# Will this change to a Trainium2 kernel pass its check?

The kernel runs 3 model parts in a row (opt, t5dec, granited) on the 8 cores of one Trainium2 chip. It is written with Tile and Bass and kept as a source tree under src/, which a build step joins into one file. The check builds it, runs it in the instruction-level simulator with the race detector on, and compares the outputs with a reference. The source before the change passes.

## The change

~~~diff
--- a/src/common/consts.py
+++ b/src/common/consts.py
@@ -1,15 +1,17 @@
 from src.common.arena import Memory, need
 from src.common.types import ALU, F32, P
+LATER = "opt.up1"
 TILES = {
     "ident": need([P, P]),
-    "identf": need([P, P], F32),
     "zeros": need([P, 512]),
-    "ones": need([P, 1]),
-    "onesf": need([P, 1], F32),
-    "neghalf": need([P, 2], F32),
     "eps5": need([P, 1], F32),
+    "identf": need([P, P], F32, LATER),
+    "ones": need([P, 1], first=LATER),
+    "onesf": need([P, 1], F32, LATER),
+    "neghalf": need([P, 2], F32, LATER),
+    "eps6": need([P, 1], F32, LATER),
 }
-VALUES = {"zeros": 0.0, "ones": 1.0, "onesf": 1.0, "neghalf": -0.5, "eps5": 1e-5}
+VALUES = {"zeros": 0.0, "ones": 1.0, "onesf": 1.0, "neghalf": -0.5, "eps5": 1e-5, "eps6": 1e-6}
 def identity(nc, out):
     nc.gpsimd.memset(out[:], 0.0)
     nc.gpsimd.affine_select(
--- a/src/granited/mlp.py
+++ b/src/granited/mlp.py
@@ -6,9 +6,9 @@
 def gate_up(g, l, xg, between):
     ps = g.bank("mm", [P, 2, P], F32)
     for c in range(KT):
-        half, row = divmod(c, KT // 2)
+        part, row = divmod(c, KT // 4)
         for q in range(4):
-            out, w = ps[32 * q : 32 * q + 32], g[f"wgu{l}{half}"][:, :, row, q::4]
+            out, w = ps[32 * q : 32 * q + 32], g[f"wgu{l}{part}"][:, :, row, q::4]
             g.nc.tensor.matmul(out, xg[:, c, :], w, start=c == 0, stop=c == KT - 1, skip_group_check=True)
         if c == 7:
             mid = between()
--- a/src/granited/plan.py
+++ b/src/granited/plan.py
@@ -13,9 +13,8 @@
         for name, width in (("wq", OWN), ("wk", HEAD), ("wv", HEAD), ("wo", OWN), ("vc", 4 * HEAD)):
             out[f"{name}{l}"] = need([P, KT, width], BF16, before, f"attn{l}")
         out[f"kc{l}"] = need([P, 64 * HEAD], BF16, f"attn{l - 1}" if l else EARLY, f"mlp{l - 1}" if l else "attn0")
-        for half in range(2):
-            out[f"wgu{l}{half}"] = need([P, 2, KT // 2, HID], BF16, before, f"mlp{l}")
-            out[f"wd{l}{half}"] = need([P, KT, OWN], BF16, f"attn{l}", f"mlp{l}")
+        out |= {f"wgu{l}{n}": need([P, 2, KT // 4, HID], BF16, before, f"mlp{l}") for n in range(4)}
+        out |= {f"wd{l}{n}": need([P, KT, OWN], BF16, f"attn{l}", f"mlp{l}") for n in range(2)}
     return out
 def _sets(slots, tiles, first=None):
     return {name: need(shape, *dtype, first=first, slots=slots) for name, (shape, *dtype) in tiles.items()}
@@ -57,7 +56,7 @@
         for l in range(LAYERS):
             first = [(self.wq, l), (self.wkv, l)] if l else [(self.kc, 0), (self.wkv, 0), (self.wq, 0)]
             units += first + [(self.vc, l), (self.wo, l)]
-            units += [(self.wgu, l, half, which) for half in range(2) for which in range(2)]
+            units += [(self.wgu, l, n) for n in range(4)]
             units += [(self.kc, l + 1)] * (l + 1 < LAYERS) + [(self.wd, l, a) for a in range(2)]
         return [lambda unit=unit, args=args: unit(*args) for unit, *args in units]
     def _tile(self, name):
@@ -80,9 +79,10 @@
         return [self._load(f"vc{l}", self.ins["v_past"][l].rearrange("(b1 b2) o (p c) e -> (b2 o p) b1 (c e)", b2=2, c=4))]
     def wo(self, l):
         return [self._load(f"wo{l}", self.ins["w_o"][l].rearrange("(c p) n -> p c n", p=P))]
-    def wgu(self, l, half, which):
-        src = self._rows(("w_gate", "w_up")[which], l)[:, half * KT // 2 : (half + 1) * KT // 2, :]
-        return [self._load(f"wgu{l}{half}", src, lambda t: t[:, which])]
+    def wgu(self, l, n):
+        rows = slice(n * KT // 4, (n + 1) * KT // 4)
+        part = lambda which: lambda t: t[:, which]
+        return [self._load(f"wgu{l}{n}", self._rows(name, l)[:, rows, :], part(i)) for i, name in enumerate(("w_gate", "w_up"))]
     def wd(self, l, half):
         return [self._load(f"wd{l}{half}", self.ins["w_down"][l].rearrange("(a p c) n -> a p c n", a=2, c=KT)[half])]
 
--- a/src/opt/attention.py
+++ b/src/opt/attention.py
@@ -76,7 +76,7 @@
     arrived, own = spread(s, "o", layer, c, done, list(done.values()), s.res[1][c], prev, traffic)
     e = total(s, "o", layer, c, 0, slice(0, 2), arrived[0], own, s.res[1][c], s.res[0][c][:], s.stat[c][:, 0:1])
     apply, gathered = own_norm(s, 1, layer, c, s.res[0][c], [e, squares(s, layer, c, s.res[0][c], e)], traffic)
-    emit = lambda: nc.vector.tensor_tensor(s.res[0][c][:], s.res[0][c][:], s.bias[:, 2 * layer + 1, :], op=ALU.add)
+    emit = lambda: nc.vector.tensor_tensor(s.res[0][c][:], s.res[0][c][:], s.bias[2 * layer + 1][:], op=ALU.add)
     biased = add(f"x1b.{layer}.{c}", "DVE", 0.42, [apply, s.c_bias[2 * layer + 1]], emit, rank=-20)
     return gathered, biased
 
--- a/src/opt/config.py
+++ b/src/opt/config.py
@@ -8,7 +8,7 @@
 EPS = 1e-05
 PAIRS = CORES // 2
 WARM_UP = 13
-WINDOWS = {("up", 0): (1, 17), ("down", 0): (20, 39), ("qkvo", 1): (48, 53), ("up", 1): (62, 95), ("down", 1): (95, 125), ("next", 1): (125, 150)}
+WINDOWS = {("up", 0): (1, 17), ("down", 0): (20, 39), ("qkvo", 1): (48, 53), ("up", 1): (62, 95), ("down", 1): (95, 125), ("next", 1): (101, 125)}
 LOCAL = 5
 LATE = 0.0
 LANES = 8
--- a/src/opt/layer.py
+++ b/src/opt/layer.py
@@ -14,7 +14,7 @@
         self.res = [per("res0_"), per("res1_")]
         self.k_t, self.v = per("k_t", LAYERS), per("v", LAYERS)
         self.vrow, self.vcol = per("vrow", 2), per("vcol", 2)
-        self.mask, self.bias = self.tile("mask"), self.tile("bias")
+        self.mask, self.bias = self.tile("mask"), per("bias", 2 * LAYERS)
         self.first_gb32, self.own_gb32 = self.tile("first_gb32"), self.tile("own_gb32")
         self.late_loads = []
         self.live = {}
--- a/src/opt/plan.py
+++ b/src/opt/plan.py
@@ -18,13 +18,13 @@
     ("k", 0): Matrix(8, KT, OWN, 8, "attn0", "attn0"),
     ("v", 0): Matrix(16, KT, OWN, 8, "attn0", "attn0"),
     ("o", 0): Matrix(24, 4, D // 2, 2, "attn0", "attn0"),
-    ("up", 0): Matrix(32, KT, HID, 2, "attn0", "mlp0"),
+    ("up", 0): Matrix(32, KT, HID, 1, "attn0", "mlp0"),
     ("down", 0): Matrix(64, KT, D // 2, 1, "mlp0", "mlp0"),
     ("q", 1): Matrix(96, KT, OWN, 4, "mlp0", "attn1"),
     ("k", 1): Matrix(104, KT, OWN, 4, "mlp0", "attn1"),
     ("v", 1): Matrix(112, KT, OWN, 4, "mlp0", "attn1"),
     ("o", 1): Matrix(120, 4, D // 2, 2, "mlp0", "attn1"),
-    ("up", 1): Matrix(0, KT, HID, 2, "mlp0", "up1"),
+    ("up", 1): Matrix(0, KT, HID, 1, "mlp0", "up1"),
     ("down", 1): Matrix(32, KT, D // 2, 1, "attn1", "down1"),
 }
 VROWS = {}
@@ -57,7 +57,7 @@
     **_named("attn0", "attn0", {"first_gb": ([P, 2, KT],), "first_gb32": ([P, 2, KT], F32)}),
     **_named(None, None, {
         **{f"vrow{i}": ([n, P],) for i, n in enumerate(N_VROWS)}, **{f"vcol{i}": ([P, n], F32) for i, n in enumerate(N_VROWS)},
-        "bias": ([P, 4, OWN],), "own_gb": ([P, 6, 2],), "own_gb32": ([P, 6, 2], F32),
+        **{f"bias{i}": ([P, OWN],) for i in range(2 * LAYERS)}, "own_gb": ([P, 6, 2],), "own_gb32": ([P, 6, 2], F32),
         **{f"tot{tag}": ([P, 32], F32) for tag in _norms()}, **{f"sc{tag}": ([P, 2], F32) for tag in _norms()},
     }),
     **_named("attn0", "attn1", {
--- a/src/opt/prompt.py
+++ b/src/opt/prompt.py
@@ -22,7 +22,7 @@
             return s.stream.small(nc.gpsimd, x_own[:], x[rows, bass.ds(s.own_column(), OWN)])
         a = add(f"xown.0.{c}", "POOL", 1.0, (), own, lat=5.0)
         s.late_loads.append(a)
-        emit = lambda c=c, x_own=x_own: nc.vector.tensor_tensor(s.res[1][c][:], x_own[:], s.bias[:, 0, :], op=ALU.add)
+        emit = lambda c=c, x_own=x_own: nc.vector.tensor_tensor(s.res[1][c][:], x_own[:], s.bias[0][:], op=ALU.add)
         s.users["prompt"].append(add(f"xb.0.{c}", "DVE", 0.3, [a, s.c_bias[0]], emit, rank=-20))
         prev.append(s.users["prompt"][-1])
     return h_ready, prev
--- a/src/opt/setup.py
+++ b/src/opt/setup.py
@@ -56,7 +56,7 @@
     s.c_own_gb = add("gb32", "DVE", 0.1, gb, lambda: nc.vector.tensor_copy(s.own_gb32[:], own[:]), rank=-60)
     s.c_bias = []
     for i, (name, layer) in enumerate((("b_o", 0), ("b_down", 0), ("b_o", 1), ("b_down", 1))):
-        load = Load(s.bias, s.bias[:, i, :], ins[name][layer : layer + 1, :].to_broadcast([P, OWN]))
+        load = Load(s.bias[i], s.bias[i][:], ins[name][layer : layer + 1, :].to_broadcast([P, OWN]))
         s.c_bias.append(bulk_load(s, f"bias.{layer}.0.{i}", 0.25, (), lambda load=load: s.stream.issue([load])))
     s.c_vcol = []
     for group in range(2):
--- a/src/opt/stages.py
+++ b/src/opt/stages.py
@@ -37,9 +37,9 @@
                 op.hold = s.plan.named("K.0.0.0")
                 op.deps.append(op.hold)
         if layer:
-            w.load("up", layer, after=s.users["qkvo", 0], window=WINDOWS["up", 1], halves=2)
+            w.load("up", layer, after=s.users["qkvo", 0], window=WINDOWS["up", 1])
         else:
-            w.load("up", 0, window=WINDOWS["up", 0], halves=2)
+            w.load("up", 0, window=WINDOWS["up", 0])
         mixed = [attention(s, layer, c, done, traffic) for c in range(CHUNKS)]
         post = [out_proj(s, w, layer, c, mixed[c], prev[c], traffic) for c in range(CHUNKS)]
         hids = [up(s, w, layer, c, post[c][0], traffic) for c in range(CHUNKS)]
@@ -57,12 +57,13 @@
     for stats in s.stats:
         s.nc.gpsimd.memset(stats[:], 0.0)
     return s
-def run(s, next_sizes):
+def run(s, next_sizes, later):
     with s.exchange.block(SEMS, [*(s.mem[name] for name in RECEIVED), s.next_rows], TURNS) as x:
         setup_consts(s)
         load_vectors(s)
         w = Weights(s)
         add_layers(s, w, Traffic(s.plan, x))
         w.prefetch(next_sizes, [*s.users["down", 0], *s.users["qkvo", 1]], WINDOWS["next", 1])
+        s.plan.add("later", "POOL", 2.0, s.users["qkvo", 1], later, rank=-90)
         s.plan.trace(s.tc)
 
--- a/src/opt/sums.py
+++ b/src/opt/sums.py
@@ -48,7 +48,7 @@
         return finish(s, layer, c, arrived, own, traffic), None
     e = total(s, "d", layer, c, 0, slice(0, 2), arrived[0], own, s.res[0][c], s.res[1][c][:], st[:, 0:1])
     apply, gathered = own_norm(s, 0, layer + 1, c, s.res[1][c], [e, squares(s, layer, c, s.res[1][c], e)], traffic)
-    emit = lambda: nc.vector.tensor_tensor(s.res[1][c][:], s.res[1][c][:], s.bias[:, 2 * layer + 2, :], op=ALU.add)
+    emit = lambda: nc.vector.tensor_tensor(s.res[1][c][:], s.res[1][c][:], s.bias[2 * layer + 2][:], op=ALU.add)
     return gathered, add(f"x2b.{layer}.{c}", "DVE", 0.42, [apply, s.c_bias[2 * layer + 2]], emit, rank=-20)
 def finish(s, layer, c, arrived, own, traffic):
     by_rank = s.h[c][:].rearrange("p s q i f -> p (s q) i f")
--- a/src/opt/weights.py
+++ b/src/opt/weights.py
@@ -29,27 +29,24 @@
             slot, m = divmod(k, n // P)
             return src[bass.ds(self._base(n, slot) + m * P, nk * P), :].rearrange("(m p) f -> p m f", p=P)
         side, q = divmod(k // 2, PAIRS)
-        rows = src[bass.ds(self._base(D // 2, side) + q * OWN, nk // 2 * OWN), :]
+        rows = src[bass.ds(self._base(D // 2, side) + q * OWN, -(-nk // 2) * OWN), :]
+        if nk == 1:
+            return rows.rearrange("(p i) f -> p i f", i=2)[:, k % 2 : k % 2 + 1, :]
         return rows.rearrange("(q p i) f -> p q i f", p=P, i=2)
-    def _issue(self, key, layer, k, part):
+    def _issue(self, key, layer, k):
         nk = MATRICES[key, layer].per_load
-        at = key, layer, k // nk
-        if at not in self.tiles:
-            self.tiles[at] = self.s.tile(f"{key}{layer}_{k}")
-        dst, src = self.tiles[at][part], self._source(key, layer, k, nk)[part]
-        if len(src.shape) == 4:
-            dst = dst.rearrange("p (q i) f -> p q i f", i=2)
-        return self.s.stream.issue([Load(self.tiles[at], dst, src)])
-    def load(self, key, layer, after=(), window=None, halves=1):
+        t = self.tiles[key, layer, k // nk] = self.s.tile(f"{key}{layer}_{k}")
+        src = self._source(key, layer, k, nk)
+        dst = t[:] if len(src.shape) == 3 else t[:].rearrange("p (q i) f -> p q i f", i=2)
+        return self.s.stream.issue([Load(t, dst, src)])
+    def load(self, key, layer, after=(), window=None):
         m = MATRICES[key, layer]
-        time = P * m.per_load * m.cols * 2 / halves / (290e3 if window else 240e3)
-        pieces = [(k, half) for k in range(0, m.tiles, m.per_load) for half in range(halves)]
+        time = P * m.per_load * m.cols * 2 / (290e3 if window else 240e3)
         self.loaded[key, layer] = []
-        for n, (k, half) in enumerate(pieces):
-            part = slice(half * P // halves, (half + 1) * P // halves)
-            emit = lambda k=k, part=part: self._issue(key, layer, k, part)
-            hold = [self._milestone(window[0] + (window[1] - window[0]) * n / len(pieces))] if window else []
-            name, lane = f"{key}.{layer}.0.{k}.{half}", "slow" if window else "lane"
+        for k in range(0, m.tiles, m.per_load):
+            emit = lambda k=k: self._issue(key, layer, k)
+            hold = [self._milestone(window[0] + (window[1] - window[0]) * k / m.tiles)] if window else []
+            name, lane = f"{key}.{layer}.0.{k}", "slow" if window else "lane"
             self.loaded[key, layer].append(bulk_load(self.s, name, time, [*after, *hold], emit, lane))
     def prefetch(self, sizes, after, window):
         for n, size in enumerate(sizes):
--- a/src/schedule.py
+++ b/src/schedule.py
@@ -1,4 +1,5 @@
 from src.common.kernel import Kernel
+from src.common.stream import RING
 from src.granited import plan as granited_plan
 from src.granited import stages as granited
 from src.granited.config import BATCH
@@ -8,6 +9,7 @@
 from src.t5dec import plan as t5dec_plan
 from src.t5dec import stages as t5dec
 from src.t5dec.layer import T5dec
+EARLY_UNITS = 5
 PLANS = {
     "opt": (opt_plan.STAGES, opt_plan.TILES, opt_plan.BANKS),
     "t5dec": (t5dec_plan.STAGES, t5dec_plan.TILES, t5dec_plan.BANKS),
@@ -20,9 +22,11 @@
         s = opt.setup(k, outs[0], t.tile("x"))
         units, sizes = t5dec_plan.first_units(t)
         k.stream.give(units)
-        opt.run(s, sizes)
+        opt.run(s, sizes[:EARLY_UNITS], later=lambda: t5dec.prepare(t))
         rows = g.tile("x_nat")[0:BATCH, :]
         with k.exchange.block(t5dec_plan.SEMS, [*t5dec.received(t), g["x_nat"]]):
+            k.stream.depth = RING
+            k.stream.advance(len(units) - EARLY_UNITS)
             t5dec.attend(t)
             t5dec.feed_forward(t)
             granited.prepare(g)
--- a/src/t5dec/plan.py
+++ b/src/t5dec/plan.py
@@ -1,29 +1,32 @@
 from src.common.arena import need
+from src.common.consts import LATER
 from src.common.stream import Load
 from src.common.types import BF16, CORES, D, F32, KT, P
 from src.t5dec.config import C, DESC_BUSY, DESC_FREE, FL, HALF, HL, KF, OWN_TILES, RT, S, T
 STAGES = ("self", "units", "cross", "ffn")
 BANKS = {}
 SEMS = 22
-EARLY = "opt.down1"
+EARLY = "opt.up1"
 def _stages(first, last, tiles):
     return {name: need(shape, *dtype, first=first, last=last) for name, (shape, *dtype) in tiles.items()}
-def _weights(last, names, at):
-    return {name: need([P, KT, C], BF16, EARLY, last, at + 8 * n) for n, name in enumerate(names)}
+def _weights(first, last, names, at):
+    return {name: need([P, KT, C], BF16, first, last, at + 8 * n) for n, name in enumerate(names)}
 TILES = {
-    **_weights("self", ("wq", "wk", "wv"), 64),
-    **{f"mem{n}": need([P, D], BF16, EARLY, "units", at) for n, at in enumerate((88, 92, 96, 100))},
-    **_weights("units", ("wck",), 104),
-    **_weights("cross", ("wcv",), 112),
-    **_weights("units", ("wo",), 120),
-    **_weights("cross", ("wcq",), 0),
+    **_weights(EARLY, "self", ("wq", "wk", "wv"), 64),
+    **{f"mem{n}": need([P, D], BF16, EARLY, "units", 88 + 4 * n) for n in range(2)},
     "g_a_row": need([1, D], BF16, EARLY, "self"),
-    "g_c_row": need([1, C], BF16, EARLY, "units"),
-    "g_m_row": need([1, C], BF16, EARLY, "units"),
+    **{f"mem{n}": need([P, D], BF16, "self", "units", 88 + 4 * n) for n in range(2, OWN_TILES)},
+    **_weights("self", "units", ("wck",), 104),
+    **_weights("self", "cross", ("wcv",), 112),
+    **_weights("self", "units", ("wo",), 120),
+    **_weights("self", "cross", ("wcq",), 0),
+    "g_c_row": need([1, C], BF16, "self", "units"),
+    "g_m_row": need([1, C], BF16, "self", "units"),
     "x": need([P, D], BF16, "opt.attn0", "self"),
+    "mask": need([P, 2, P], BF16, LATER, "self"),
     **_stages("self", "self", {
-        "mask": ([P, 2, P],), "g_a": ([P, KT], F32),
-        **{f"{name}": ([P, 1], F32) for name in ("ssq1", "rs1_ms", "rs1", "scale1")}, "rsb1": ([P, T], F32),
+        "g_a": ([P, KT], F32),
+        **{f"{name}": ([P, 1], F32) for name in ("ssq1", "rs1", "scale1")}, "rsb1": ([P, T], F32),
         "qsT": ([P, 2, T],), "ksT": ([P, 2, T],), "vs": ([P, C],),
         "ss_bias": ([P, HL], F32), "ss_sum": ([P, HL], F32), "ss_p": ([P, HL, P],), "ss_pT": ([P, HL, T],),
         "ss_rinv": ([P, HL], F32), "ss_rb": ([P, HL, 32], F32), "ss_rq": ([P, T], F32),
--- a/src/t5dec/self_attention.py
+++ b/src/t5dec/self_attention.py
@@ -2,14 +2,15 @@
 from src.common.consts import causal
 from src.common.evacuate import evacuate
 from src.common.exchange import SPREAD
-from src.common.norms import square_sums
+from src.common.norms import root_exp, root_log, square_sums
 from src.common.softmax import exp_rows, max_bias
 from src.common.transpose import turn
-from src.common.types import ALU, BF16, F32, HEAD, KT, P
+from src.common.types import ALU, BF16, D, F32, HEAD, KT, P
 from src.t5dec.config import C, HL, MASKED, T, WARM_K, WARM_Q, WARM_S, WARM_START, WARM_V, WARM_X
 from src.t5dec.layer import flat
-from src.t5dec.scales import broadcast_tokens, gains, inv_rms
+from src.t5dec.scales import broadcast_tokens, gains
 def prepare(st):
+    st.const.make("identf", "ones", "onesf", "neghalf", "eps6")
     mask = st.tile("mask")
     for n in range(2):
         causal(st.nc, mask[:, n, :], MASKED)
@@ -45,7 +46,9 @@
         gain = st["g_a"][:, ks].unsqueeze(2).broadcast_to([P, 8, T])
         st.nc.vector.tensor_tensor(out=hT[:, ks, :], in0=ps[:], in1=gain, op=ALU.mult)
 def x_scales(st, bank):
-    rs = inv_rms(st, "rs1", st["ssq1"][:])
+    rs = st.tile("rs1")
+    root_log(st.nc, rs[:], st["ssq1"][:], st.const["eps6"][:], 1.0 / D)
+    root_exp(st.nc, rs[:])
     evacuate(st.nc, "DVE", st.tile("scale1")[:], rs[:], scale=0.125)
     broadcast_tokens(st, rs, bank, st.tile("rsb1")[:])
 def qk(st, name, w, bank, scaled=False):
--- a/src/t5dec/stages.py
+++ b/src/t5dec/stages.py
@@ -1,4 +1,3 @@
-from src.common.stream import RING
 from src.t5dec.config import OWN_TILES, UNITS_B
 from src.t5dec.cross import cross_attention, cross_project
 from src.t5dec.ffn import down_project, hidden
@@ -12,9 +11,6 @@
     return [st.tile(name) for name in (*RECEIVED, *(f"memT{n + OWN_TILES}" for n in range(OWN_TILES)))]
 def attend(st):
     x = st.exchange
-    st.stream.depth = RING
-    st.const.make("zeros", "ident", "identf", "ones", "onesf", "neghalf")
-    prepare(st)
     own_columns(st)
     self_attention(st)
     st.stream.issue(second_loads(st))
~~~

## Review

The diff changes weight and bias tiles in src/opt/plan.py: per_load of "up" falls from 2 to 1 and the bias tile splits into four. Starting from those hunks, this look asks which slots, first and last stages the opt tiles and weights declare, and how STAGES and slots are listed there.

~~~text
$ cat -n src/opt/plan.py | sed -n '1,80p'
1	from typing import NamedTuple
2	from src.common.arena import need
3	from src.common.types import BF16, CORES, D, F32, KT, OWN, P
4	from src.opt.config import CHUNKS, HID, HT, LAYERS, LOCAL, PAIRS, T
5	STAGES = ("attn0", "mlp0", "attn1", "up1", "down1")
6	BANKS = {"acc": (0, 5), "s": (5, 2), "t": (7, 1)}
7	ROTATING = {"sm": 3, "p": 4, "pt": 2, "yp": 2}
8	SEMS = 45
9	class Matrix(NamedTuple):
10	    at: int
11	    tiles: int
12	    cols: int
13	    per_load: int
14	    first: str
15	    last: str
16	MATRICES = {
17	    ("q", 0): Matrix(0, KT, OWN, 8, "attn0", "attn0"),
18	    ("k", 0): Matrix(8, KT, OWN, 8, "attn0", "attn0"),
19	    ("v", 0): Matrix(16, KT, OWN, 8, "attn0", "attn0"),
20	    ("o", 0): Matrix(24, 4, D // 2, 2, "attn0", "attn0"),
21	    ("up", 0): Matrix(32, KT, HID, 2, "attn0", "mlp0"),
22	    ("down", 0): Matrix(64, KT, D // 2, 1, "mlp0", "mlp0"),
23	    ("q", 1): Matrix(96, KT, OWN, 4, "mlp0", "attn1"),
24	    ("k", 1): Matrix(104, KT, OWN, 4, "mlp0", "attn1"),
25	    ("v", 1): Matrix(112, KT, OWN, 4, "mlp0", "attn1"),
26	    ("o", 1): Matrix(120, 4, D // 2, 2, "mlp0", "attn1"),
27	    ("up", 1): Matrix(0, KT, HID, 2, "mlp0", "up1"),
28	    ("down", 1): Matrix(32, KT, D // 2, 1, "attn1", "down1"),
29	}
30	VROWS = {}
31	N_VROWS = [0, 0]
32	for _group, _name, _rows in ((0, "b_q", 2), (0, "b_k", 2), (1, "b_v", 2), (1, "b_up", HT)):
33	    VROWS[_name] = (_group, N_VROWS[_group], _rows)
34	    N_VROWS[_group] += _rows * LAYERS
35	OWN_NORMS = ((1, 0), (0, 1), (1, 1))
36	def _weights():
37	    out = {}
38	    for (key, layer), m in MATRICES.items():
39	        for k in range(0, m.tiles, m.per_load):
40	            at = m.at + 2 * k * m.cols / 1024
41	            out[f"{key}{layer}_{k}"] = need([P, m.per_load, m.cols], BF16, m.first, m.last, at)
42	    return out
43	def _chunks(first, last, tiles, n=CHUNKS):
44	    return {f"{name}{i}": need(shape, *dtype, first=first, last=last) for name, (shape, *dtype) in tiles.items() for i in range(n)}
45	def _named(first, last, tiles):
46	    return {name: need(shape, *dtype, first=first, last=last) for name, (shape, *dtype) in tiles.items()}
47	def _norms():
48	    return [f"{kind}{layer}{c}" for kind, layer in OWN_NORMS for c in range(CHUNKS)]
49	def _heads():
50	    return [f"{layer}.{c}.{j}" for layer in range(LAYERS) for c in range(CHUNKS) for j in range(2)]
51	TILES = {
52	    **_weights(),
53	    **{f"x_full{c}": need([P, D], BF16, "attn0", "attn0", (64, 100, 104)[c]) for c in range(CHUNKS)},
54	    **{f"x_norm{c}": need([P, D], BF16, "attn0", "attn0", 108 + 4 * c) for c in range(CHUNKS)},
55	    **{f"x_own{c}": need([P, OWN], BF16, "attn0", "attn0", 120 + c / 2) for c in range(CHUNKS)},
56	    **_chunks("attn0", "attn0", {"bn": ([P, 4, 6], F32), "mv": ([P, 2], F32), "rstd": ([P, 1], F32)}),
57	    **_named("attn0", "attn0", {"first_gb": ([P, 2, KT],), "first_gb32": ([P, 2, KT], F32)}),
58	    **_named(None, None, {
59	        **{f"vrow{i}": ([n, P],) for i, n in enumerate(N_VROWS)}, **{f"vcol{i}": ([P, n], F32) for i, n in enumerate(N_VROWS)},
60	        "bias": ([P, 4, OWN],), "own_gb": ([P, 6, 2],), "own_gb32": ([P, 6, 2], F32),
61	        **{f"tot{tag}": ([P, 32], F32) for tag in _norms()}, **{f"sc{tag}": ([P, 2], F32) for tag in _norms()},
62	    }),
63	    **_named("attn0", "attn1", {
64	        "mask": ([P, T], F32), **{f"{name}{tag}": ([P, 2], F32) for tag in _heads() for name in ("nmin", "rsum")},
65	    }),
66	    **_chunks(None, None, {
67	        "h": ([P, 2, PAIRS, 2, P],), "m": ([P, 3, 2, P],), "hid": ([P, 2, HT, P],), "stats": ([P, CORES, 32], F32),
68	    }),
69	    **_chunks("attn0", "attn1", {"mix": ([P, 2, 2, P],)}),
70	    **_chunks(None, None, {
71	        "stat": ([P, 32], F32), "stat_t": ([P, 32], F32), "h_src": ([P, 2, P],), "xn": ([P, OWN],),
72	        "res0_": ([P, OWN], F32), "res1_": ([P, OWN], F32),
73	    }),
74	    **_chunks("attn0", "attn1", {"q_t": ([P, 2, P],)}),
75	    **_chunks("attn0", "attn1", {"k_t": ([P, 2, T],), "v": ([P, CHUNKS, OWN],)}, LAYERS),
76	    "sm": need([P, T], F32, "attn0", "attn1", slots=ROTATING["sm"]),
77	    "p": need([P, T], BF16, "attn0", "attn1", slots=ROTATING["p"]),
78	    "pt": need([P, 2, CHUNKS, P], BF16, "attn0", "attn1", slots=ROTATING["pt"]),
79	    "yp": need([P, PAIRS, 2, P], slots=ROTATING["yp"]),
80	}
~~~

The lists show fixed offsets per weight, mask and softmax tiles ending at attn1, and ("up", 1) placed from 0 onward; besides the weights, lines 53-57, 63-65, 69 and 74-78 give the stage-bounded tiles. need comes from src/common/arena.py by line 2. This look asks how the arena places tiles with and without an offset, how stages bound sharing, and what happens to tiles when memory runs out.

~~~text
$ cat -n src/common/arena.py | sed -n '1,75p'
1	import math
2	from typing import NamedTuple
3	from concourse import mybir
4	from src.common.types import BF16, F32
5	KIB = 1024
6	CAPACITY = 207 * KIB
7	ALIGN = 32
8	BANK = 2 * KIB
9	BANKS = 8
10	class Need(NamedTuple):
11	    shape: tuple
12	    dtype: object
13	    first: str | None
14	    last: str | None
15	    at: float | None
16	    slots: int
17	def need(shape, dtype=BF16, first=None, last=None, at=None, slots=1):
18	    return Need(tuple(shape), dtype, first, last, at, slots)
19	def slot_bytes(shape, dtype):
20	    return -(-math.prod(shape[1:]) * mybir.dt.size(dtype) // ALIGN) * ALIGN
21	def place(needs, stages):
22	    at, taken = {}, []
23	    size = {name: n.slots * slot_bytes(n.shape, n.dtype) for name, (_, _, n) in needs.items()}
24	    for name in sorted(needs, key=lambda name: (needs[name][2].at is None, -size[name])):
25	        first, last, n = needs[name]
26	        lo, hi = stages.index(first), stages.index(last)
27	        assert lo <= hi, name
28	        busy = sorted((a, b, other) for a, b, f, l, other in taken if f <= hi and lo <= l)
29	        if n.at is None:
30	            spot = 0
31	            for a, b, _ in busy:
32	                if spot + size[name] <= a:
33	                    break
34	                spot = max(spot, b)
35	        else:
36	            spot = int(n.at * KIB)
37	            clash = [other for a, b, other in busy if a < spot + size[name] and spot < b]
38	            assert not clash, f"{name} is pinned onto {clash}"
39	        assert spot + size[name] <= CAPACITY, f"no bytes left for {name}"
40	        at[name] = spot
41	        taken.append((spot, spot + size[name], lo, hi, name))
42	    return at
43	class Arena:
44	    def __init__(self, tc, layers):
45	        stages = [f"{layer}.{stage}" for layer, (own, _, _) in layers.items() for stage in own]
46	        self.needs, self.sets = {}, {}
47	        for layer, (own, needs, sets) in layers.items():
48	            for name, n in needs.items():
49	                ends = (n.first or (own or stages)[0], n.last or (own or stages)[-1])
50	                first, last = (s if "." in s else f"{layer}.{s}" for s in ends)
51	                self.needs[f"{layer}.{name}"] = (first, last, n)
52	            self.sets |= {f"{layer}.{name}": banks for name, banks in sets.items()}
53	        self.at = place(self.needs, stages)
54	        self.sbuf = tc.tile_pool(name="arena", bufs=1)
55	        self.psum = tc.psum_pool(name="banks", bufs=1)
56	    def __enter__(self):
57	        self.sbuf_pool, self.psum_pool = self.sbuf.__enter__(), self.psum.__enter__()
58	        return self
59	    def __exit__(self, *args):
60	        self.psum.__exit__(*args)
61	        self.sbuf.__exit__(*args)
62	class Memory:
63	    def __init__(self, arena, layer):
64	        self.arena, self.layer, self.tiles = arena, layer, {}
65	    def tile(self, name, shape=None):
66	        key = f"{self.layer}.{name}"
67	        n = self.arena.needs[key][2]
68	        shape = list(shape or n.shape)
69	        assert slot_bytes(shape, n.dtype) <= slot_bytes(n.shape, n.dtype), name
70	        how = dict(tag=key, bufs=n.slots) if n.slots > 1 else {}
71	        self.tiles[name] = self.arena.sbuf_pool.tile(shape, n.dtype, name=name, offset=self.arena.at[key], **how)
72	        return self.tiles[name]
73	    def bank(self, where, shape, dtype=F32, name=None):
74	        if isinstance(where, int):
75	            return self.arena.psum_pool.tile(list(shape), dtype, name=name or f"bank{where}", offset=BANK * where)
~~~

place() lets tiles share bytes only when stage ranges are disjoint, and sbuf tiles are allocated when tile() is called. The diff adds later after s.users["qkvo", 1] at rank -90 in src/opt/stages.py. Does that file show which operations that list holds?

~~~text
$ cat -n src/opt/stages.py | sed -n '1,70p'
1	from src.opt.attention import attention, out_proj
2	from src.opt.config import CHUNKS, LANES, LAYERS, PAIRS, SLOW_LOADS, WINDOWS
3	from src.opt.layer import Opt
4	from src.opt.mlp import down, up
5	from src.opt.plan import BANKS, RECEIVED, ROTATING, SEMS, TURNS
6	from src.opt.prompt import prompt
7	from src.opt.qkv import qkv
8	from src.opt.scheduler import Plan
9	from src.opt.setup import load_vectors, setup_consts
10	from src.opt.sums import combine
11	from src.opt.traffic import Traffic
12	from src.opt.weights import Weights
13	from src.common.types import P
14	def store(s, c, n, arrived):
15	    rows = s.out[c * P : (c + 1) * P, :]
16	    if c == 0:
17	        dst, src = (t.rearrange("t (b f) -> t b f", b=2) for t in (rows, s.next_rows[:]))
18	    else:
19	        dst = rows.rearrange("t (b q i f) -> t i q b f", b=2, q=PAIRS, i=2)[:, n]
20	        src = s.h[c][:].rearrange("p s (q b) i f -> p (s q) b i f", b=2)[:, :, :, n]
21	    part = lambda t, b: t[:, b] if c == 0 else t[:, :, b]
22	    emit = lambda: [q.dma_start(out=part(dst, b), in_=part(src, b)) for b, q in enumerate((s.nc.sync, s.nc.scalar))]
23	    s.plan.add(f"store.1.{c}.{n}", "SP", 0.6, [arrived], emit, lat=2.0)
24	def add_layers(s, w, traffic):
25	    h_ready, prev = prompt(s)
26	    for key in "qkvo":
27	        w.load(key, 0)
28	    for layer in range(LAYERS):
29	        if layer:
30	            start, end = WINDOWS["qkvo", 1]
31	            for n, key in enumerate("qkvo"):
32	                window = [start + (end - start) * k / 4 for k in (n, n + 1)]
33	                w.load(key, layer, after=s.users["prompt"], window=window)
34	        done = [qkv(s, w, layer, c, h_ready[c]) for c in range(CHUNKS)]
35	        if layer == 0:
36	            for op in s.late_loads:
37	                op.hold = s.plan.named("K.0.0.0")
38	                op.deps.append(op.hold)
39	        if layer:
40	            w.load("up", layer, after=s.users["qkvo", 0], window=WINDOWS["up", 1], halves=2)
41	        else:
42	            w.load("up", 0, window=WINDOWS["up", 0], halves=2)
43	        mixed = [attention(s, layer, c, done, traffic) for c in range(CHUNKS)]
44	        post = [out_proj(s, w, layer, c, mixed[c], prev[c], traffic) for c in range(CHUNKS)]
45	        hids = [up(s, w, layer, c, post[c][0], traffic) for c in range(CHUNKS)]
46	        w.load("down", layer, after=s.users["up", 0] if layer else s.users["prompt"], window=WINDOWS["down", layer])
47	        parts = [down(s, w, layer, c, hids[c], post[c][1], traffic) for c in range(CHUNKS)]
48	        sums = [combine(s, layer, c, *parts[c], traffic) for c in range(CHUNKS)]
49	        h_ready, prev = [gathered for gathered, _ in sums], [biased for _, biased in sums]
50	    for c in range(CHUNKS):
51	        for n, arrived in enumerate(sums[c][0]):
52	            store(s, c, n, arrived)
53	def setup(k, out, next_rows):
54	    slots = ROTATING | {name: banks for name, (_, banks) in BANKS.items()} | {"s": 1, "lane": LANES, "slow": SLOW_LOADS}
55	    s = Opt(k, out, Plan(slots), next_rows)
56	    k.stream.depth = LANES
57	    for stats in s.stats:
58	        s.nc.gpsimd.memset(stats[:], 0.0)
59	    return s
60	def run(s, next_sizes):
61	    with s.exchange.block(SEMS, [*(s.mem[name] for name in RECEIVED), s.next_rows], TURNS) as x:
62	        setup_consts(s)
63	        load_vectors(s)
64	        w = Weights(s)
65	        add_layers(s, w, Traffic(s.plan, x))
66	        w.prefetch(next_sizes, [*s.users["down", 0], *s.users["qkvo", 1]], WINDOWS["next", 1])
67	        s.plan.trace(s.tc)
~~~

The diff touches line 79 of src/opt/attention.py, and s.users["qkvo", 1] may be filled there, which the lines of plan.py and arena.py did not show. The question is which attention operations feed that list, and which of them read mask, sm, p, pt, mix, q_t, k_t and v, whose stages end at attn1.

~~~text
$ cat -n src/opt/attention.py | sed -n '1,80p'
1	from src.common.evacuate import evacuate
2	from src.common.matmul import accumulate
3	from src.common.softmax import exp_rows, min_of_negated, weigh
4	from src.common.types import ALU, BF16, HEAD, P
5	from src.opt.config import COL, PAIRS, T
6	from src.opt.norm import own_norm, squares
7	from src.opt.sums import spread, total
8	def softmax(s, layer, c, j, r, scores, nmin, rsum):
9	    nc, add, tag, n = s.nc, s.plan.add, f"{layer}.{c}.{j}", (c + 1) * P
10	    mask, one = s.mask[:, T - n :], slice(r, r + 1)
11	    def row_max():
12	        s.live["sm", c, j, r] = sm = s.tile("sm", [P, n])
13	        min_of_negated(nc, nmin[:, one], sm[:], s.live["s", c, j, r][:], mask)
14	    def expo():
15	        s.live["p", c, j, r] = p = s.tile("p", [P, n])
16	        exp_rows(nc, p[:], s.live["sm", c, j, r][:], nmin[:, one], -1.0, rsum[:, one])
17	    def norm():
18	        p = s.live["p", c, j, r]
19	        weigh(nc, p[:], p[:], rsum[:, one], rsum[:, one])
20	    release = [(scores, "s")] if r == 1 else ()
21	    b = add(f"max.{tag}.{r}", "DVE", 0.08 + n * 0.00104, [scores, s.c_mask], row_max, acquire=("sm",), release=release)
22	    e = add(f"exp.{tag}.{r}", "ACT", 0.28 + n * 0.00083, [b], expo, acquire=("p",), release=[(b, "sm")])
23	    return e, lambda: add(f"norm.{tag}.{r}", "DVE", 0.34 + n * 0.00026, [e], norm)
24	def attention(s, layer, c, done, traffic):
25	    nc, add = s.nc, s.plan.add
26	    n, nk = (c + 1) * P, c + 1
27	    mixed = []
28	    for j in range(2):
29	        tag = f"{layer}.{c}.{j}"
30	        nmin, rsum = s.tile(f"nmin{tag}"), s.tile(f"rsum{tag}")
31	        def scores(j=j):
32	            for r in range(2):
33	                s.live["s", c, j, r] = s.bank("s", [P, n])
34	            for r in range(2):
35	                half = slice(r * HEAD, (r + 1) * HEAD)
36	                q, k = s.q_t[c][half, j, :], s.k_t[layer][half, j, :n]
37	                nc.tensor.matmul(s.live["s", c, j, r][:], q, k, start=True, stop=True)
38	        deps = [done[c]["q", j], *(done[i]["k", j] for i in range(nk))]
39	        a = add(f"S.{tag}", "PE", n * COL + 0.08, deps, scores, acquire=("s",))
40	        exps, norms = zip(*(softmax(s, layer, c, j, r, a, nmin, rsum) for r in range(2)))
41	        probs = [norm() for norm in norms]
42	        def turned(j=j):
43	            s.live["pt", c, j] = ps = s.bank("t", [P, 2, nk, P], BF16)
44	            for r in range(2):
45	                for k in range(nk):
46	                    nc.tensor.transpose(ps[:, r, k, :], s.live["p", c, j, r][:, k * P : (k + 1) * P], s.const["ident"][:])
47	        t = add(f"PT.{tag}", "PE", 2 * n * COL + 0.08, probs, turned, acquire=("t",), release=[(e, "p") for e in exps])
48	        def unturn(j=j):
49	            s.live["pts", c, j] = pt = s.tile("pt", [P, 2, nk, P])
50	            evacuate(nc, "DVE", pt[:], s.live["pt", c, j][:])
51	        u = add(f"PTe.{tag}", "DVE", 0.14 + 2 * n * 0.00052, [t], unturn, acquire=("pt",), release=[(t, "t")])
52	        def mix(j=j):
53	            s.live["mix", c, j] = ps = s.bank("acc", [P, P])
54	            pt = s.live["pts", c, j]
55	            for k in range(nk):
56	                for r in range(2):
57	                    head, rows = (2 * j + r) * HEAD, slice(r * HEAD, (r + 1) * HEAD)
58	                    v = s.v[layer][:, k, head : head + HEAD]
59	                    nc.tensor.matmul(ps[rows, :], v, pt[:, r, k, :], start=k == 0, stop=k == nk - 1)
60	        m = add(f"PV.{tag}", "PE", nk * 0.07 + 0.1, [u, *(done[i]["v"] for i in range(nk))], mix, acquire=("acc",), release=[(u, "pt")])
61	        emit = lambda j=j: evacuate(nc, "ACT", s.mix[c][:, 0, j, :], s.live["mix", c, j][:], bias=s.vec("b_v", layer, j))
62	        mixed.append(add(f"mixe.{tag}", "ACT", 0.33, [m, s.c_vcol[1]], emit, release=[(m, "acc")]))
63	    sibling, own = (s.mix[c][:, slot].rearrange("p j f -> p (j f)") for slot in (1, 0))
64	    return mixed, traffic.pair(f"mix.{layer}.{c}.0", sibling, own, mixed)
65	def out_proj(s, w, layer, c, mixed, prev, traffic):
66	    nc, add = s.nc, s.plan.add
67	    wt = lambda k, i: w.slot("o", layer, k).rearrange("p (q i f) -> p q i f", i=2, f=P)[:, :, i, :]
68	    done = {}
69	    for i in range(2):
70	        def mm(i=i):
71	            s.live["o", c, i] = ps = s.bank("acc", [P, PAIRS, P])
72	            return accumulate(nc, ps[:], ((s.mix[c][:, k // 2, k % 2, :], wt(k, i)) for k in range(4)))
73	        deps = [*mixed[0], mixed[1], *w.ready("o", layer)]
74	        done[i] = add(f"O.{layer}.{c}.{i}", "PE", 4 * 4 * P * COL, [*deps, done.get(0)], mm, acquire=("acc",))
75	    s.users["qkvo", layer] += done.values()
76	    arrived, own = spread(s, "o", layer, c, done, list(done.values()), s.res[1][c], prev, traffic)
77	    e = total(s, "o", layer, c, 0, slice(0, 2), arrived[0], own, s.res[1][c], s.res[0][c][:], s.stat[c][:, 0:1])
78	    apply, gathered = own_norm(s, 1, layer, c, s.res[0][c], [e, squares(s, layer, c, s.res[0][c], e)], traffic)
79	    emit = lambda: nc.vector.tensor_tensor(s.res[0][c][:], s.res[0][c][:], s.bias[:, 2 * layer + 1, :], op=ALU.add)
80	    biased = add(f"x1b.{layer}.{c}", "DVE", 0.42, [apply, s.c_bias[2 * layer + 1]], emit, rank=-20)
~~~

Attention lines 63-75 answer: every chunk's O adds to users["qkvo", layer], after mixed and traffic.pair, which sends own mix bytes. The hazards are later re-tiling of mix bytes while the send or the exchange block holds them, trace order, weights slots, ring depth and the Pool queue. This grep asks what RECEIVED and TURNS hold and where block, depth and LAYERS are defined.

~~~text
$ grep -rnE 'RECEIVED|TURNS|def block|def pair|def advance|def give|\.depth|RING|UNITS_B|Arena\(|def named|def bulk_load|LAYERS =|CHUNKS =|first_units|def second_loads' src
src/schedule.py:21:        units, sizes = t5dec_plan.first_units(t)
src/common/stream.py:3:RING = 16
src/common/stream.py:14:        self.ring = [tc.alloc_semaphore(f"stream{n}") for n in range(RING)]
src/common/stream.py:15:        self.issued, self.depth = 0, RING
src/common/stream.py:19:        turns = [self.ring[(self.issued + n) % self.depth] for n in range(len(loads))]
src/common/stream.py:39:    def give(self, units):
src/common/stream.py:41:    def advance(self, count, after=()):
src/common/gathers.py:5:def pair(x, key, dst, src, local=TURN, apart=False):
src/common/gathers.py:7:def paired(x, key, dst):
src/common/exchange.py:26:    def block(self, sems, buffers, turns=0):
src/common/kernel.py:8:        self.arena = Arena(tc, layers | {"const": ((), TILES, {})})
src/t5dec/stages.py:1:from src.common.stream import RING
src/t5dec/stages.py:2:from src.t5dec.config import OWN_TILES, UNITS_B
src/t5dec/stages.py:10:RECEIVED = ("mix1_all", "u1_all", "rows1", "mix2_all", "u2_all", "rows2", "hid_all", "outg")
src/t5dec/stages.py:12:    return [st.tile(name) for name in (*RECEIVED, *(f"memT{n + OWN_TILES}" for n in range(OWN_TILES)))]
src/t5dec/stages.py:15:    st.stream.depth = RING
src/t5dec/stages.py:22:    memory_units(st, UNITS_B)
src/t5dec/config.py:18:UNITS_B = "T0 *1 K0 T1 K1 X0 T2 K2 V0 G0 V1 T3 V2"
src/t5dec/plan.py:87:def first_units(st):
src/t5dec/plan.py:94:def second_loads(st):
src/opt/stages.py:5:from src.opt.plan import BANKS, RECEIVED, ROTATING, SEMS, TURNS
src/opt/stages.py:56:    k.stream.depth = LANES
src/opt/stages.py:61:    with s.exchange.block(SEMS, [*(s.mem[name] for name in RECEIVED), s.next_rows], TURNS) as x:
src/opt/traffic.py:39:    def pair(self, name, dst, src, deps):
src/opt/config.py:4:LAYERS = 2
src/opt/config.py:5:CHUNKS = T // P
src/opt/plan.py:81:RECEIVED = tuple(f"{name}{c}" for name in ("h", "m", "mix", "hid", "stats") for c in range(CHUNKS))
src/opt/plan.py:82:TURNS = LOCAL
src/opt/weights.py:6:def bulk_load(s, name, time, after, emit, lane="lane"):
src/opt/scheduler.py:24:    def named(self, name):
src/granited/stages.py:5:from src.granited.plan import RECEIVED, SEMS, Units
src/granited/stages.py:16:    return [g.tile(name) for name in RECEIVED]
src/granited/config.py:2:LAYERS = 3
src/granited/layer.py:10:    def advance(self, *gate):
src/granited/plan.py:51:RECEIVED = (*(f"{name}{l}" for name in ("mg", "xm", "hg", "xa") for l in range(2)), "out_rows")
~~~

The grep answers: RECEIVED in src/opt/plan.py line 81 includes mix, h, m, hid and stats tiles, and src/opt/stages.py line 61 gives them to exchange.block; mix ends at attn1 by stage. How does src/common/exchange.py use these buffers at entry, in sends and at exit?

~~~text
$ cat -n src/common/exchange.py | sed -n '1,80p'
1	from contextlib import contextmanager
2	from functools import reduce
3	from operator import or_
4	from typing import Any, NamedTuple
5	from concourse import bass
6	from src.common.order import Covered
7	from src.common.routes import FIRST, arms, count, place_of
8	from src.common.types import CORES
9	GROUPS = [list(range(CORES))]
10	TURN = object()
11	BY_RANK = dict(repeat="R p f -> S p R f")
12	ROWS = dict(repeat="R p f -> S (R p) f")
13	SPREAD = dict(repeat="R (i j) f -> S (R i) (j f)", sizes={"i": 16, "j": 8})
14	class Transfer(NamedTuple):
15	    peer: int
16	    src: Any
17	    dst: Any
18	    key: Any
19	    engines: int
20	    rows: int = 0
21	class Exchange:
22	    def __init__(self, tc):
23	        self.tc, self.nc, self.cc = tc, tc.nc, None
24	        self.sent = Covered(tc, "sent", "the arrival counts the core's own broadcast")
25	    @contextmanager
26	    def block(self, sems, buffers, turns=0):
27	        with self.tc.collective(replica_groups=GROUPS, sems=sems + turns, shared_outs=[b[:] for b in buffers]) as self.cc:
28	            self.turns, self.spare = list(self.cc.sems[:turns]), list(self.cc.sems[turns:])
29	            self.of, self.open, self.turn = {}, {}, 0
30	            yield self
31	            for slot in [*self.open]:
32	                self._wait_out(slot)
33	    def sem(self, key):
34	        if key not in self.of:
35	            self.of[key] = self.spare.pop(0)
36	        return self.of[key]
37	    def _wait_out(self, slot):
38	        inc, sources = self.open.pop(slot)
39	        self.cc.wait_inc(slot, inc, acquire_for_writing=sources, block_collective=True)
40	    def _local(self, local, inc, sources):
41	        if local is None:
42	            return {}
43	        slot = self.sem(local) if local is not TURN else self.turns[self.turn % len(self.turns)]
44	        self.turn += local is TURN
45	        if local is TURN and slot in self.open:
46	            self._wait_out(slot)
47	        total, earlier = self.open.get(slot, (0, []))
48	        self.open[slot] = (total + inc, [*earlier, *sources])
49	        return {"local_sem": slot}
50	    def settle(self, local):
51	        self._wait_out(self.sem(local))
52	    def release(self, local):
53	        inc, sources = self.open.pop(self.sem(local))
54	        self.cc.wait_inc(self.sem(local), inc, acquire_for_writing=sources)
55	    def broadcast(self, key, dst, src, pattern, local=None):
56	        how = self._local(local, self.nc.gpsimd.remote_dma_broadcast_local_sem_inc, [src])
57	        inc = self.cc.remote_dma_broadcast_einops(dst, src, remote_sem=self.sem(key), **how, **pattern)
58	        self.sent.add(self.cc.triggers[-1])
59	        return inc
60	    def send(self, transfers, local=None, sources=None, apart=False):
61	        how = {}
62	        if local is not None:
63	            todo = transfers(FIRST, FIRST.logical % CORES)
64	            inc = count(reduce(or_, (t.engines for t in todo)))
65	            how = self._local(local, inc, sources or [t.src for t in todo])
66	        for arm, rank in arms(self.tc):
67	            fused = [self._fused(arm, t) for t in transfers(arm, rank)]
68	            if fused:
69	                inst = self.cc.remote_dma_fused(fused, **how)
70	                if apart:
71	                    self.sent.free(inst)
72	    def _fused(self, arm, t):
73	        at = place_of(arm, t.peer)
74	        to = bass.Dst(t.dst, rid=at.rid, pnc=at.pnc, write_sem=self.sem(t.key).sem)
75	        if not t.rows:
76	            return bass.RemoteDMATransfer(srcs=[bass.Src(t.src)], dsts=[to], dma_engine_mask=t.engines)
77	        packets = [bass.DmaForm("packet", rows=t.rows)]
78	        return bass.RemoteDMATransfer(pieces=[([bass.Src(t.src)], [to])], forms=packets, dma_engine_mask=t.engines)
79	    def arrive(self, key, inc, buffers):
80	        return self.cc.wait_inc(self.sem(key), inc, acquire=buffers)
~~~

Next, src/common/stream.py holds give at line 39 and advance at line 41; the diff moves stream.depth = RING into src/schedule.py and adds a call of advance there. How does the ring of semaphores order loads at depth LANES against depth RING?

~~~text
$ cat -n src/common/stream.py | sed -n '1,60p'
1	from typing import Any, NamedTuple
2	from src.common.order import behind
3	RING = 16
4	class Load(NamedTuple):
5	    tile: Any
6	    out: Any
7	    src: Any
8	    desc: int | None = None
9	class Section(NamedTuple):
10	    ins: Any
11	class Stream:
12	    def __init__(self, tc):
13	        self.tc, self.nc = tc, tc.nc
14	        self.ring = [tc.alloc_semaphore(f"stream{n}") for n in range(RING)]
15	        self.issued, self.depth = 0, RING
16	        self.units = []
17	    def issue(self, loads, after=(), tap=None, done=None):
18	        tc, nc = self.tc, self.nc
19	        turns = [self.ring[(self.issued + n) % self.depth] for n in range(len(loads))]
20	        self.issued += len(loads)
21	        done, total = dict(done or {}), {}
22	        for sem, load in zip(turns, loads):
23	            total[sem.name] = total.get(sem.name, 0) + 16
24	            done[sem, total[sem.name]] = [load.tile]
25	        sent = {}
26	        with tc.tile_critical(done=done, name="stream"):
27	            section = Section(tc.active_crit_inst)
28	            for sem, load in zip(turns, loads):
29	                if sent.get(sem.name):
30	                    nc.sync.wait_ge(sem, sent[sem.name])
31	                how = {} if load.desc is None else {"max_dma_last_dim": load.desc}
32	                nc.sync.dma_start(out=load.out, in_=load.src, **how).then_inc(sem, 16)
33	                sent[sem.name] = sent.get(sem.name, 0) + 16
34	            if tap:
35	                tap(lambda engine, n: engine.wait_ge(turns[n], 16))
36	        for inst in after:
37	            behind(tc, section, inst, "the stream leaves the DMA engines to others")
38	        return section
39	    def give(self, units):
40	        self.units += units
41	    def advance(self, count, after=()):
42	        units, self.units = self.units[:count], self.units[count:]
43	        loads = [load for unit in units for load in unit()]
44	        return self.issue(loads, after) if loads else None
45	    def small(self, queue, out, src):
46	        return queue.dma_start(out=out, in_=src)
~~~

The exchange lines answer: line 27 passes every buffer to tc.collective as shared_outs for the whole block, and exit waits remaining turns; stream lines show issue rotating semaphores modulo depth. The hazard is that mix is released and re-tiled inside the block. Which library lines define how collective treats shared_outs at its entry and exit?

~~~text
$ grep -rnE 'shared_outs|block_collective|def collective|acquire_for_writing' lib/concourse
(library or docs, not printed)
~~~

The grep answered where: lib/concourse/tile.py lines 607-734 name shared_outs, block_collective and the acquire lists, and bear on mix in src/common/exchange.py line 27. Does the description bind shared buffers from entry to the end of the collective?

~~~text
$ cat -n lib/concourse/tile.py | sed -n '596,670p'
(library or docs, not printed)
~~~

Those lines say of a send with local_sem= that the kernel has to declare its increment and its sources by wait_inc in the arm that sent it, and that Tile itself does not follow when it is done; they did not show shared_outs binding bytes to the exit. By src/opt/attention.py line 64 mix is sent with traffic.pair; does src/opt/traffic.py use TURN?

~~~text
$ cat -n src/opt/traffic.py | sed -n '1,75p'
1	from src.common import gathers, handover
2	from src.common.exchange import BY_RANK, TURN
3	from src.common.types import CORES
4	from src.opt.config import LATE
5	SHARE = (2.2, 2.2)
6	FORWARD = (0.9, 1.8)
7	TINY = (0.2, 3.0)
8	PAIR = (0.5, 1.6)
9	SWAP = (1.3, 2.6)
10	COLLECT = (1.2, 2.4)
11	def key_of(name):
12	    kind, _, *rest = name.split(".")
13	    if kind in ("stat", "h", "fwdh"):
14	        rest = rest[:1]
15	    kind = kind.removeprefix("o").removeprefix("d") if kind.endswith("2a") else kind
16	    return (kind, *rest)
17	class Traffic:
18	    def __init__(self, plan, x):
19	        self.plan, self.x = plan, x
20	    def _op(self, name, emit, deps, times, release=()):
21	        trigger = self.plan.add(name, "POOL", 0.15, deps, emit)
22	        return self.plan.add(f"net.{name}", "DMA", times[0], [trigger], lat=times[1] + LATE, release=release, rank=50)
23	    def gather(self, name, pairs, deps):
24	        x, key = self.x, key_of(name)
25	        def emit():
26	            total = sum(x.broadcast(key, dst, src, BY_RANK, TURN) for dst, src in pairs)
27	            return x.arrive(key, total, [dst for dst, _ in pairs])
28	        return self._op(name, emit, deps, TINY)
29	    def _two_steps(self, name, far, near, deps):
30	        first = self._op(name, far, deps, SHARE)
31	        first.deps[0].alone = True
32	        return [first, self._op("fwd." + name, near, [first], FORWARD)]
33	    def share(self, name, buf, src, deps):
34	        far = lambda: gathers.share(self.x, key_of(name), buf, src)
35	        near = lambda: gathers.forward(self.x, key_of("fwd" + name), buf)
36	        return self._two_steps(name, far, near, deps)
37	    def hand_over(self, name, rows, own, deps):
38	        return self._two_steps(name, *handover.by_side(self.x, name, rows, own), deps)[1]
39	    def pair(self, name, dst, src, deps):
40	        x, key = self.x, key_of(name)
41	        def emit():
42	            gathers.pair(x, key, dst, src)
43	            gathers.paired(x, key, dst)
44	        return self._op(name, emit, deps, PAIR)
45	    def swap(self, name, buf, get_src, deps, release, part):
46	        emit = lambda: gathers.swap(self.x, key_of(name), ("read", name), buf, get_src(), part)
47	        return self._op(name, emit, deps, SWAP, release)
48	    def collect(self, name, buf, deps):
49	        key, others = key_of(name), range(1, CORES)
50	        def emit():
51	            gathers.to_rank0(self.x, (key, key), buf[:, 0], lambda rank: buf[:, rank], itself=False)
52	            gathers.at_rank0(self.x, [(key, others, 1, [buf[:, r] for r in others])])
53	        return self._op(name, emit, deps, COLLECT)
~~~

The answer: gather names TURN in src/opt/traffic.py line 26 and pair relies on gathers.pair, which defaults to TURN (src/common/gathers.py line 5); when mix's turn ends was not shown. The other side is placement. Which t5dec tiles in src/t5dec/plan.py share stage self with the diff's new mask?

~~~text
$ cat -n src/t5dec/plan.py | sed -n '22,100p'
22	    "g_m_row": need([1, C], BF16, EARLY, "units"),
23	    "x": need([P, D], BF16, "opt.attn0", "self"),
24	    **_stages("self", "self", {
25	        "mask": ([P, 2, P],), "g_a": ([P, KT], F32),
26	        **{f"{name}": ([P, 1], F32) for name in ("ssq1", "rs1_ms", "rs1", "scale1")}, "rsb1": ([P, T], F32),
27	        "qsT": ([P, 2, T],), "ksT": ([P, 2, T],), "vs": ([P, C],),
28	        "ss_bias": ([P, HL], F32), "ss_sum": ([P, HL], F32), "ss_p": ([P, HL, P],), "ss_pT": ([P, HL, T],),
29	        "ss_rinv": ([P, HL], F32), "ss_rb": ([P, HL, 32], F32), "ss_rq": ([P, T], F32),
30	    }),
31	    **_stages("self", "units", {
32	        "xs": ([P, C],), "ss_mix": ([P, 2, T],),
33	        "mix1_all": ([P, KT, T],), **{f"memT{n}": ([P, KT, P],) for n in (4, 5)},
34	    }),
35	    **_stages("self", "cross", {
36	        "hT": ([P, KT, T],), "kT": ([P, 2, S],), "u1_all": ([P, KT, T],), "rows1": ([CORES, T], F32),
37	        "mix2_all": ([P, 2, KT, HALF],), **{f"memT{n}": ([P, KT, P],) for n in (6, 7)},
38	    }),
39	    **_stages("self", "ffn", {
40	        "u2_all": ([P, KT, T],), "rows2": ([CORES, T], F32), "hid_all": ([P, KF, T],), "outg": ([P, CORES, C],),
41	    }),
42	    **_stages("units", "units", {
43	        **{f"memT{n}": ([P, KT, P],) for n in range(OWN_TILES)}, "xsT": ([P, 2, T],), "x0g": ([P, 2, T], F32),
44	        "o_u": ([P, 2, T],), "o_sq": ([P, 2, T],),
45	    }),
46	    **_stages("units", "cross", {
47	        "g_c": ([P, 2], F32), "g_m": ([P, 2], F32), "v": ([P, RT, C],), "wco": ([P, KT, C],),
48	        "o_x": ([P, 2, T], F32), "o_row": ([1, T], F32), "x1g": ([P, 2, T], F32),
49	    }),
50	    **_stages("units", "ffn", {f"{name}{n}": ([P, 4, FL],) for n in (0, 1) for name in ("wg", "wu")}),
51	    **_stages("cross", "cross", {
52	        **{f"qcT{a}": ([P, 2, HALF],) for a in range(2)}, **{f"cs_p{n}": ([P, S],) for n in range(4)},
53	        **{f"cs_pT{n}": ([P, 8, P],) for n in range(4)}, **{f"cs_{name}": ([P, 4], F32) for name in ("bias", "sum")},
54	        **{name: ([P, 2], F32) for name in ("rs2_ms", "rs2", "scale2", "scale2n", "cs_rinv0", "cs_rinv1")},
55	        **{f"cs_mixed{a}": ([P, 2, 64],) for a in range(2)}, "co_sq": ([P, 2, T],),
56	    }),
57	    **_stages("cross", "ffn", {
58	        **{f"{name}{n}": ([P, 4, FL],) for n in (2, 3) for name in ("wg", "wu")},
59	        **{f"wd{n}": ([P, 5, C],) for n in range(8)}, **{f"cs_mix{a}": ([P, 2, HALF],) for a in range(2)},
60	        "co_x": ([P, 2, T], F32), "co_u": ([P, 2, T],), "co_row": ([1, T], F32), "x2n": ([P, C], F32),
61	    }),
62	    **_stages("ffn", "ffn", {
63	        **{f"{name}{n}": ([P, T], F32) for n in range(5) for name in ("gs", "gl", "us")},
64	        **{f"hid{n}": ([P, T],) for n in range(5)}, "rs3_ms": ([P, 1], F32), "rs3": ([P, 1], F32),
65	        "rsb3": ([P, T], F32),
66	    }),
67	    "res": need([P, C], BF16, "ffn", "granited.attn0"),
68	}
69	class Loads:
70	    def __init__(self, st, desc):
71	        self.st, self.ins, self.desc = st, st.ins, desc
72	    def _load(self, name, src):
73	        t = self.st.tile(name)
74	        return [Load(t, t[:], src, self.desc)]
75	    def row(self, name):
76	        return self._load(name + "_row", self.ins[name].rearrange("(o c) -> o c", o=1))
77	    def square(self, name):
78	        return self._load(name, self.ins["w_" + name[1:]].rearrange("(p k) c -> p k c", p=P))
79	    def mem(self, n):
80	        return self._load(f"mem{n}", self.ins["mem"][P * n : P * n + P, :])
81	    def ffn(self, n):
82	        part = lambda src: self.ins[src].rearrange("(p k) c -> p k c", p=P)[:, 4 * n : 4 * n + 4, :]
83	        return self._load(f"wg{n}", part("w_gate")) + self._load(f"wu{n}", part("w_up"))
84	    def down(self, parts):
85	        src = self.ins["w_down"].rearrange("(p k) c -> p k c", p=P)
86	        return [load for n in parts for load in self._load(f"wd{n}", src[:, 5 * n : 5 * n + 5, :])]
87	def first_units(st):
88	    loads = Loads(st, DESC_BUSY)
89	    row, square, mem = loads.row, loads.square, loads.mem
90	    units = [lambda: row("g_a") + square("wq"), lambda: square("wk"), lambda: square("wv"), lambda: mem(0)]
91	    units += [lambda: square("wck"), lambda: mem(1), lambda: mem(2) + row("g_c") + row("g_m"), lambda: square("wcv")]
92	    units += [lambda: mem(3), lambda: square("wo"), lambda: square("wcq")]
93	    return units, [8192, 8192, 8192, 4096, 8192, 4096, 4096, 8192, 4096, 8192, 8192]
94	def second_loads(st):
95	    busy = Loads(st, DESC_BUSY)
96	    return busy.ffn(0) + busy.ffn(1) + busy.square("wco")
97	def third_loads(st, parts):
98	    free = Loads(st, DESC_FREE)
99	    return free.ffn(2) + free.ffn(3) + free.down(parts)
100	def last_loads(st, parts):
~~~

Config sizes and granited's tiles are unread, so mask or identf on mix bytes was not decided. A later use of the same turn, or the exit of the block in src/common/exchange.py if the turn is still open, names mix's source again. Which docs lines say what happens when a tile taking overlapping bytes is allocated before a last access to the old tile?

~~~text
$ grep -rnE 'deadlock|overlapping tile|same (bytes|offset|address)|offset=|released? (tile|slot)|after (it|the tile) (is|was) released|last (use|access|reader)' docs
(library or docs, not printed)
~~~

The docs lines (docs/trainium-docs/programming-models/02-tile.md) answer: with offset=, the first write into a tile is held until the tiles written before it on those bytes have been used for the last time, and one instruction that reads a tile and writes a different one on those bytes ends the compile as a deadlock; no line says whether Pool may reorder here. Placement of identf and mask and scheduler order stay unread, so the mix hazard is open. Does the changed kernel pass its check?

## Verdict

1. The change starts constants and the t5dec mask at opt.up1 and writes them in later, inside the opt exchange block, after s.users["qkvo", 1].
2. Before, t5dec.attend made identf, ones, onesf, neghalf and the mask after that block; those constants had no first stage, and the mask had stage self (the diff).
3. Softmax tiles: attention.py lines 38-75 chain max, exp, norm, PT, PTe, PV, mixe and O, and O fills the list that later waits on. This closes sm, p, pt, k_t, v and q_t.
4. Loads: first_units line 91 puts wck fifth, so it loads early although its stage is self. Its bytes, 104-112 KiB, held k1 until attn1, and the prefetch follows those users (stages.py line 66). This is likely harmless.
5. mix ends at attn1 (plan.py line 69), but pair sends it on a TURN slot (traffic.py line 42, gathers.py line 5). exchange.py lines 31-39 name its source again at a later wait, at the latest at the block's exit. place() (arena.py line 28) may give those bytes to an up1 tile.
6. Open: granited sizes were not read, so the overlap is not proved; scheduler.py was not read either. If a new tile lies on mix, its first write waits for mix's last use, and the wait that names mix again may stand behind that write. This weighs most, likely a cycle.

Forecast: deadlock.

## The check

~~~text
tile_stack_opt_t5dec_granited.py: 53 modules, 2698 lines
E   concourse.bass_interp.DeadlockException: Deadlock detected!
E   Tile ones_10807 (needed by I-10808, InstMemset from src/common/consts.py:34) is waiting for a slot of tag 'offset=189952 bytes=32 bufs=1 align_bytes=32' of pool 'arena' (bufs=1); live tiles on the bytes of that tag's free slots: mix0_109.
E   If tiles on the same bytes must be live at the same time, give one of them other bytes, for example with offset= or a larger ring window.
Core 0 deadlocked waiting for tile slot ones_10807 (space=SB, bytes=4096, tag=Some("offset=189952 bytes=32 bufs=1 align_bytes=32_arena_95")) in I-10808
(cores stuck: [0]; every core's waits and its program are in check.log)
1 failed
~~~

## Finding the cause

The result answers: the check fails with a deadlock, since ones from src/common/consts.py line 34 waits for the bytes at offset 189952 that mix0 still holds. The pair in src/common/gathers.py sends mix. Which local slot and which sources does pair record, so that a later wait still names mix?

~~~text
$ cat -n src/common/gathers.py | sed -n '1,40p'
1	from src.common.exchange import TURN, Transfer
2	from src.common.routes import DIE, PAIRS, TO_SIDE, TO_SIDE_AND_SELF, arms, count, engines_to, place_of
3	from src.common.types import CORES, ENG
4	SIBLING = 1
5	def pair(x, key, dst, src, local=TURN, apart=False):
6	    x.send(lambda arm, rank: [Transfer(rank ^ SIBLING, src, dst, key, DIE)], local, apart=apart)
7	def paired(x, key, dst):
8	    return x.arrive(key, count(DIE), [dst])
9	def share(x, key, buf, src, by_side=False):
10	    def transfers(arm, rank):
11	        dst = buf[:, rank % 2 if by_side else 0, rank // 2]
12	        return [Transfer(rank ^ n, src, dst, key, engines) for n, engines in TO_SIDE_AND_SELF.items()]
13	    x.send(transfers, TURN)
14	    got = buf if by_side else buf[:, 0]
15	    return x.arrive(key, sum(map(count, TO_SIDE_AND_SELF.values())), [got])
16	def forward(x, key, buf, by_side=False):
17	    half = lambda n: buf[:, n].rearrange("p q f -> p (q f)")
18	    def transfers(arm, rank):
19	        src, dst = (rank % 2, rank % 2) if by_side else (0, 1)
20	        return [Transfer(rank ^ SIBLING, half(src), half(dst), key, DIE)]
21	    x.send(transfers, TURN, sources=[buf] if by_side else None)
22	    return x.arrive(key, count(DIE), [buf if by_side else buf[:, 1]])
23	def swap(x, key, read, buf, src, part):
24	    def transfers(arm, rank):
25	        ends = lambda n: (src[:, (rank ^ n) // 2, part], buf[:, n // 2 - 1, part])
26	        return [Transfer(rank ^ n, *ends(n), key, engines) for n, engines in TO_SIDE.items()]
27	    x.send(transfers, read, sources=[src[:, :, part]])
28	    x.release(read)
29	    return x.arrive(key, sum(map(count, TO_SIDE.values())), [buf[:, :, part]])
30	def to_rank0(x, keys, src, dst, itself):
31	    x.send(
32	        lambda arm, rank: [Transfer(0, src, dst(rank), keys[rank // (CORES // 2)], engines_to(rank, 0))]
33	        if rank or itself
34	        else []
35	    )
36	def at_rank0(x, arrivals, store=None):
37	    for arm, rank in arms(x.tc, (ENG.Pool, ENG.SP) if store else (ENG.Pool,)):
38	        if rank == 0:
39	            for n, (key, ranks, times, buffers) in enumerate(arrivals):
40	                x.arrive(key, times * sum(count(engines_to(r, 0)) for r in ranks), buffers)
~~~

The lines answer: pair defaults to TURN, so send records its source mix on the turn's open list, which src/common/exchange.py lines 45-48 wait on later. Which instructions does check.log show around mix0 and ones, and does a wait on Pool stand behind the memset?

~~~text
$ grep -rnE 'mix0_|mix1_10|mix2_|ones_10807|I-1080[0-9]|waiting for' check.log
2:Core 0, ins I-10810, InstMemset from src/common/consts.py:34 deadlocked waiting for instruction I-10808, InstMemset from src/common/consts.py:34 to start in instruction I-10810
3:Core 0, ins I-10812, InstMemset from src/common/consts.py:34 deadlocked waiting for instruction I-10810, InstMemset from src/common/consts.py:34 to start in instruction I-10812
4:Core 0, ins I-10814, InstMemset from src/common/consts.py:34 deadlocked waiting for instruction I-10812, InstMemset from src/common/consts.py:34 to start in instruction I-10814
5:Core 0, ins I-10825, InstTensorTensor from src/opt/sums.py:19 deadlocked waiting for instruction I-10814, InstMemset from src/common/consts.py:34 to start in instruction I-10825
6:Core 0, ins I-10826, InstTensorTensor from src/opt/norm.py:19 deadlocked waiting for instruction I-10825, InstTensorTensor from src/opt/sums.py:19 to start in instruction I-10826
7:Core 0, ins I-10827, InstTensorTensor from src/opt/norm.py:19 deadlocked waiting for instruction I-10826, InstTensorTensor from src/opt/norm.py:19 to complete in instruction I-10827
8:Core 0, ins I-10828, InstTensorTensor from src/opt/norm.py:19 deadlocked waiting for instruction I-10827, InstTensorTensor from src/opt/norm.py:19 to complete in instruction I-10828
9:Core 0, ins I-10828, InstTensorTensor from src/opt/norm.py:19 deadlocked waiting for instruction I-10826, InstTensorTensor from src/opt/norm.py:19 to complete in instruction I-10828
10:Core 0, ins I-10829, InstStreamTranspose from src/opt/norm.py:20 deadlocked waiting for instruction I-10827, InstTensorTensor from src/opt/norm.py:19 to complete in instruction I-10829
11:Core 0, ins I-10829, InstStreamTranspose from src/opt/norm.py:20 deadlocked waiting for instruction I-10826, InstTensorTensor from src/opt/norm.py:19 to complete in instruction I-10829
12:Core 0, ins I-10829, InstStreamTranspose from src/opt/norm.py:20 deadlocked waiting for instruction I-10828, InstTensorTensor from src/opt/norm.py:19 to complete in instruction I-10829
13:Core 0, ins I-10830, InstTensorScalarPtr from src/opt/norm.py:13 deadlocked waiting for instruction I-10829, InstStreamTranspose from src/opt/norm.py:20 to complete in instruction I-10830
14:Core 0, ins I-10831, InstTensorScalarPtr from src/opt/norm.py:14 deadlocked waiting for instruction I-10830, InstTensorScalarPtr from src/opt/norm.py:13 to complete in instruction I-10831
15:Core 0, ins I-11091, InstTensorTensor from src/opt/sums.py:36 deadlocked waiting for instruction I-10831, InstTensorScalarPtr from src/opt/norm.py:14 to start in instruction I-11091
16:Core 0, ins I-11092, InstTensorTensor from src/opt/sums.py:36 deadlocked waiting for instruction I-11091, InstTensorTensor from src/opt/sums.py:36 to complete in instruction I-11092
17:Core 0, ins I-11093, InstActivation from src/common/norms.py:6 deadlocked waiting for instruction I-10831, InstTensorScalarPtr from src/opt/norm.py:14 to complete in instruction I-11093
[cut]
~~~

check.log answers: later memsets queue behind the one for ones, then sums, norms and the broadcast in src/common/exchange.py line 57, and the wait of line 39 comes behind that broadcast. This patch gives mix the life of the other buffers in RECEIVED. Does the check pass when mix lasts through the whole opt layer?

The message names ones, which waits at consts.py line 34 for bytes at offset 189952 that mix0 still holds. src/opt/plan.py line 69 ends mix at attn1, so place() in src/common/arena.py line 28 may give its bytes to a tile that starts at opt.up1. The diff's LATER constants start there, and later in src/opt/stages.py writes them inside the exchange block. pair in src/common/gathers.py lines 5-6 sends mix on a TURN, and exchange.py lines 37-39 name it again when that turn is waited on. check.log shows the next memsets, sums, norms and a broadcast behind the blocked memset, and a wait of line 39 behind that broadcast. The memset thus likely waits for mix0's release, and that release for a wait behind the memset.

~~~diff
--- a/src/opt/plan.py
+++ b/src/opt/plan.py
@@ -66,7 +66,7 @@
     **_chunks(None, None, {
         "h": ([P, 2, PAIRS, 2, P],), "m": ([P, 3, 2, P],), "hid": ([P, 2, HT, P],), "stats": ([P, CORES, 32], F32),
     }),
-    **_chunks("attn0", "attn1", {"mix": ([P, 2, 2, P],)}),
+    **_chunks(None, None, {"mix": ([P, 2, 2, P],)}),
     **_chunks(None, None, {
         "stat": ([P, 32], F32), "stat_t": ([P, 32], F32), "h_src": ([P, 2, P],), "xn": ([P, OWN],),
         "res0_": ([P, OWN], F32), "res1_": ([P, OWN], F32),
~~~

With mix live from attn0 to down1, no tile that starts at opt.up1 can take its bytes, and the exchange waits can name mix until the block ends. The constants likely land on other attn1 bytes such as k_t, v or p, whose readers precede the O matmuls. The check likely passes.

~~~text
tile_stack_opt_t5dec_granited.py: 53 modules, 2698 lines
Relative error of output 0 in the simulator: 5.267e-03
Relative error of output 1 in the simulator: 6.729e-03
Relative error of output 2 in the simulator: 7.735e-03
1 passed
~~~

## Why

The diff lets ones start at opt.up1, and later writes it inside the opt exchange block. src/opt/plan.py line 69 ended mix at attn1, so place() could give ones bytes of mix0. By docs/trainium-docs/programming-models/02-tile.md, the first write into a tile placed with offset= is held until tiles written earlier on those bytes have had their last use. But pair sends mix on a TURN, and src/common/exchange.py names that source again when the turn is waited on. Tile's scheduler stopped at the build, with ones waiting for bytes on which mix0 was live. With mix kept through all opt stages, the check passed; the runs do not isolate which later access held mix0.

Here mix ending at attn1 held while ones had no first stage, failed once ones took mix0's bytes inside the block, and mix kept through opt held again.

Read before the verdict: src/opt/plan.py:1-80, src/common/arena.py:1-75, src/opt/stages.py:1-70, src/opt/attention.py:1-80, src/common/exchange.py:1-80, src/common/stream.py:1-60, lib/concourse/tile.py:596-670, src/opt/traffic.py:1-75, src/t5dec/plan.py:22-100.
